# Will this change to a Trainium2 kernel pass its check?

The kernel runs 3 model parts in a row (pe, gru, lumina) on the 8 cores of one Trainium2 chip. It is written with Tile and Bass and kept as a source tree under src/, which a build step joins into one file. The check builds it, runs it in the instruction-level simulator with the race detector on, and compares the outputs with a reference. The source before the change passes.

## The change

~~~diff
--- a/src/common/rope.py
+++ b/src/common/rope.py
@@ -1,23 +1,27 @@
 from src.common.names import ALU, P
 class Tables:
-    def __init__(self, wide, banks):
-        self.wide, self.banks, self.turned, self.copied = wide, banks, {}, {}
-    def add(self, k, angles, out):
-        nc, sb, g = k.nc, k.sb, len(self.copied)
-        n, slot = angles.shape[1], 4 * (g % 2)
-        k.pool.after(k.pe, self.turned.get(g - 2))
-        for h in range(2):
-            src = angles.unsqueeze(3).broadcast_to([P, n, 32, 2])
-            spread = k.pool.mark(nc.gpsimd.tensor_copy(self.wide[:, slot : slot + n, h], src))
-        ps = sb.bank_bf(self.banks[g % 2])
+    def __init__(self, wide, bank):
+        self.wide, self.bank, self.turned, self.copied = wide, bank, 0, 0
+    def add(self, k, jobs):
+        nc, sb = k.nc, k.sb
+        k.pool.after(k.pe, self.turned)
+        for i, (angles, _) in enumerate(jobs):
+            n = angles.shape[1]
+            for h in range(2):
+                src = angles.unsqueeze(3).broadcast_to([P, n, 32, 2])
+                spread = k.pool.mark(nc.gpsimd.tensor_copy(self.wide[:, 4 * i : 4 * i + n, h], src))
         k.pe.after(k.pool, spread)
-        k.pe.after(k.act, self.copied.get(g - 2))
-        for t in range(n):
-            src = self.wide[:, slot + t].rearrange("p h i two -> p (h i two)")
-            inst = nc.tensor.transpose(ps[:, t * P : (t + 1) * P], src, sb.k_ident[:, :])
-        self.turned[g] = k.pe.mark(inst)
-        k.act.after(k.pe, self.turned[g])
-        self.copied[g] = k.act.mark(nc.scalar.copy(out, ps[:, 0 : n * P].rearrange("p (t c b) -> p t c b", c=8, b=16)))
+        k.pe.after(k.act, self.copied)
+        ps = sb.bank_bf(self.bank)
+        for i, (angles, _) in enumerate(jobs):
+            for t in range(angles.shape[1]):
+                src = self.wide[:, 4 * i + t].rearrange("p h i two -> p (h i two)")
+                inst = nc.tensor.transpose(ps[:, (4 * i + t) * P : (4 * i + t + 1) * P], src, sb.k_ident[:, :])
+        self.turned = k.pe.mark(inst)
+        k.act.after(k.pe, self.turned)
+        for i, (angles, out) in enumerate(jobs):
+            cols = ps[:, 4 * i * P : (4 * i + angles.shape[1]) * P]
+            self.copied = k.act.mark(nc.scalar.copy(out, cols.rearrange("p (t c b) -> p t c b", c=8, b=16)))
 class Turn:
     cos = sin = done = turned = None
 def rotate(k, raw, raw_mark, n, cos, sin, bank, bank_free, t1, t2, before, outs, adder):
--- a/src/lumina/enter.py
+++ b/src/lumina/enter.py
@@ -3,7 +3,7 @@
 from src.common.names import ALU, P
 from src.lumina import load, mod
 from src.lumina.config import EPS, KC, SHIFT_A, XC
-BANK_X, BANK_N, BANKS_ANGLES = 5, 6, (4, 7)
+BANK_X, BANK_N, BANK_ANGLES = 5, 6, 7
 def turn(k, rows, mark, bank, out, copier):
     ps = k.sb.bank_bf(bank)[:, 0 : XC * 32]
     k.pe.after(*mark)
@@ -43,10 +43,9 @@
     for line, mark in free:
         k.pe.after(line, mark)
     batch.done(k.pool)
-    tables = rope.Tables(sb.l_angx, BANKS_ANGLES)
-    for i, out in enumerate((sb.l_cosT, sb.l_sinT)):
-        tables.add(k, sb.l_angn[:, i], out[:, :].rearrange("p (c s b) -> p s c b", s=2, b=16))
-    return tables.copied[1]
+    angles = rope.Tables(sb.l_angx, BANK_ANGLES)
+    angles.add(k, [(sb.l_angn[:, i], out[:, :].rearrange("p (c s b) -> p s c b", s=2, b=16)) for i, out in enumerate((sb.l_cosT, sb.l_sinT))])
+    return angles.copied
 def blank(k):
     nc, sb = k.nc, k.sb
     nc.vector.memset(sb.l_qa[64:128, :, :], 0.0)
--- a/src/pe/first.py
+++ b/src/pe/first.py
@@ -3,6 +3,7 @@
 from src.pe.config import CHUNKS, TILES, columns
 LAST = {3: 0, 7: 1, 9: 2}
 ROTATE = {8: 0, 10: 1, 12: 2}
+ANGLES = {6: 0, 9: 1, 11: 2}
 IDLE = {1: 3, 2: 3, 3: 3, 7: 2, 9: 2}
 def blank(k):
     nc, sb = k.nc, k.sb
@@ -15,8 +16,7 @@
     p.blank = blank(k)
     tables.use(k, tables.GATES)
     loads.consts.done(k.pe)
-    jobs = [(sb.pe_angn[:, i, c[0] : c[0] + c[1]], columns(out, c)) for c in CHUNKS for i, out in enumerate((sb.pe_cosT, sb.pe_sinT))]
-    angles = rope.Tables(sb.pe_angx, (4, 5))
+    angles = rope.Tables(sb.pe_angx, project.BANK_SPARE)
     norm.stats(k, n, 0, loads.x[0])
     norm.rows(k, n, 0)
     norm.stats(k, n, 1, loads.x[1])
@@ -30,17 +30,18 @@
             norm.rows(k, n, t)
         if t - 1 < TILES:
             norm.scale(k, n, t - 1)
+            k.pe.after(k.act, angles.copied)
             norm.turn(k, n, t - 1, (0, 1), project.BANK_SPARE, IDLE.get(t - 1, 0))
         if t == 3:
             scaled, bias = project.fold(k, loads.qkv, loads.early)
-        if 5 <= t < 8:
+        i = ANGLES.get(t)
+        if i is not None:
             loads.angles.done(k.pool)
-            angles.add(k, *jobs[2 * t - 10])
-            angles.add(k, *jobs[2 * t - 9])
+            c = CHUNKS[i]
+            angles.add(k, [(sb.pe_angn[:, a, c[0] : c[0] + c[1]], columns(out, c)) for a, out in enumerate((sb.pe_cosT, sb.pe_sinT))])
         i = ROTATE.get(t)
         if i is not None:
-            k.pe.after(k.act, angles.copied[5])
-            project.turn(k, p, i, CHUNKS[i], angles.copied[5], k.dve if i == 2 else k.pool)
+            project.turn(k, p, i, CHUNKS[i], angles.copied, k.dve if i == 2 else k.pool)
             project.values(k, p, i, CHUNKS[i], marks[i][2], bias)
         i = LAST.get(t - 1)
         if i is not None:
~~~

## Review

The diff moves the pe angle transposes to project.BANK_SPARE and reschedules them by a new ANGLES map in src/pe/first.py. This reads the whole of that file from its first line: what is the order of the steps in the loop around the hunk, which marks are used, and what is the last t?

~~~text
$ cat -n src/pe/first.py | sed -n '1,70p'
1	from src.common import rope, tables
2	from src.pe import norm, project
3	from src.pe.config import CHUNKS, TILES, columns
4	LAST = {3: 0, 7: 1, 9: 2}
5	ROTATE = {8: 0, 10: 1, 12: 2}
6	IDLE = {1: 3, 2: 3, 3: 3, 7: 2, 9: 2}
7	def blank(k):
8	    nc, sb = k.nc, k.sb
9	    k.pool.chain(nc.gpsimd.memset(sb.pe_va[:, :, 64:192], 1.0))
10	    k.pool.chain(nc.gpsimd.memset(sb.pe_qa[64:128, :, :], 0.0))
11	    return k.pool.chain(nc.gpsimd.memset(sb.pe_ka[64:128, :, :], 1.0))
12	def run(k, loads):
13	    sb = k.sb
14	    n, p = norm.Norm(), project.Chunks()
15	    p.blank = blank(k)
16	    tables.use(k, tables.GATES)
17	    loads.consts.done(k.pe)
18	    jobs = [(sb.pe_angn[:, i, c[0] : c[0] + c[1]], columns(out, c)) for c in CHUNKS for i, out in enumerate((sb.pe_cosT, sb.pe_sinT))]
19	    angles = rope.Tables(sb.pe_angx, (4, 5))
20	    norm.stats(k, n, 0, loads.x[0])
21	    norm.rows(k, n, 0)
22	    norm.stats(k, n, 1, loads.x[1])
23	    norm.rows(k, n, 1)
24	    norm.scale(k, n, 0)
25	    norm.turn(k, n, 0, (0, 1), project.BANK_SPARE, 10)
26	    marks = {}
27	    for t in range(2, TILES + 3):
28	        if t < TILES:
29	            norm.stats(k, n, t, loads.x[t])
30	            norm.rows(k, n, t)
31	        if t - 1 < TILES:
32	            norm.scale(k, n, t - 1)
33	            norm.turn(k, n, t - 1, (0, 1), project.BANK_SPARE, IDLE.get(t - 1, 0))
34	        if t == 3:
35	            scaled, bias = project.fold(k, loads.qkv, loads.early)
36	        if 5 <= t < 8:
37	            loads.angles.done(k.pool)
38	            angles.add(k, *jobs[2 * t - 10])
39	            angles.add(k, *jobs[2 * t - 9])
40	        i = ROTATE.get(t)
41	        if i is not None:
42	            k.pe.after(k.act, angles.copied[5])
43	            project.turn(k, p, i, CHUNKS[i], angles.copied[5], k.dve if i == 2 else k.pool)
44	            project.values(k, p, i, CHUNKS[i], marks[i][2], bias)
45	        i = LAST.get(t - 1)
46	        if i is not None:
47	            marks[i] = project.products(k, p, i, CHUNKS[i], [(k.act, n.copied[t - 1]), (k.dve, scaled)])
48	            project.raw(k, p, i, CHUNKS[i][3], marks[i])
49	    k.norms, p.last = n, marks[2][2]
50	    return p
~~~

The lines showed the order inside one step: stats and rows, scale, turn with (0, 1) and BANK_SPARE as arguments, fold at t == 3, angles, rotate, then products; t runs from 2 to TILES + 2. BANK_SPARE and the functions turn, values, products and raw come from src/pe/project.py, named in the diff. Which bank is BANK_SPARE, and which of those functions write or wait for it?

~~~text
$ cat -n src/pe/project.py | sed -n '1,80p'
1	from src.common import rope
2	from src.common.names import ACT, ALU, P
3	from src.pe.config import CHUNKS, KC
4	BANK_Q, BANK_K, BANKS_TURN, BANK_V, BANK_SPARE = 2, 3, (4, 5), 6, 7
5	def fold(k, weights, early):
6	    nc, sb = k.nc, k.sb
7	    weights.done(k.pe)
8	    early.done(k.pe)
9	    ps, pv = sb.bank(BANK_Q), sb.bank(BANK_K)[:, 0:P]
10	    for i in range(2):
11	        for c in range(KC):
12	            nc.tensor.matmul(ps[:, i : i + 1], lhsT=sb.w_qkv[:, i, c], rhs=sb.v_ba[:, c : c + 1], start=(c == 0), stop=False)
13	        inst = nc.tensor.matmul(ps[:, i : i + 1], lhsT=sb.v_bqkv[:, i], rhs=sb.k_ones[0:1, 0:1], start=False, stop=True)
14	    qk = k.pe.mark(inst)
15	    for c in range(KC):
16	        nc.tensor.matmul(pv, lhsT=sb.v_ba[:, c : c + 1].broadcast_to([P, P]), rhs=sb.w_qkv[:, 2, c], start=(c == 0), stop=False)
17	    v = k.pe.mark(nc.tensor.matmul(pv, lhsT=sb.k_ones[0:1, :], rhs=sb.v_bqkv[:, 2], start=False, stop=True))
18	    early.done(k.dve)
19	    gains = k.dve.mark(nc.vector.tensor_copy(sb.v_gaf[:, :], sb.v_ga[:, :]))
20	    k.dve.after(k.pe, qk)
21	    nc.vector.tensor_copy(sb.v_cqk[:, :], ps[:, 0:2])
22	    k.act.after(k.pe, v)
23	    bias = k.act.mark(nc.scalar.copy(sb.pe_cvb[:, :], pv))
24	    k.dve.after(k.pe, v)
25	    k.dve.after(k.dve, gains)
26	    for c in range(KC):
27	        inst = nc.vector.tensor_scalar_mul(sb.w_qkv[:, :, c], sb.w_qkv[:, :, c], sb.v_gaf[:, c : c + 1])
28	    return k.dve.mark(inst), bias
29	class Chunks:
30	    def __init__(self):
31	        self.raw, self.turns, self.values = {}, {}, {}
32	def products(k, s, i, chunk, ready):
33	    nc, sb = k.nc, k.sb
34	    _, _, t0, n, _, _ = chunk
35	    for line, mark in ready:
36	        k.pe.after(line, mark)
37	    marks = []
38	    for which, bank in enumerate((BANK_Q, BANK_K)):
39	        ps = sb.bank(bank)[:, 0:n]
40	        k.pe.after(k.act, s.raw.get((i - 1, which)))
41	        for c in range(KC):
42	            inst = nc.tensor.matmul(ps, lhsT=sb.w_qkv[:, which, c], rhs=sb.pe_hT[:, c, t0 : t0 + n], start=(c == 0), stop=(c == KC - 1))
43	        marks.append(k.pe.mark(inst))
44	    ps = sb.bank(BANK_V)[:, 0:n]
45	    k.pe.after(k.dve, s.values.get(i - 1))
46	    for t in range(n // P):
47	        for c in range(KC):
48	            at = t0 + t * P
49	            inst = nc.tensor.matmul(ps[:, t * P : (t + 1) * P], lhsT=sb.pe_hT[:, c, at : at + P], rhs=sb.w_qkv[:, 2, c], start=(c == 0), stop=(c == KC - 1))
50	    marks.append(k.pe.mark(inst))
51	    return marks
52	def raw(k, s, i, n, marks):
53	    for which, bank in enumerate((BANK_Q, BANK_K)):
54	        k.act.after(k.pe, marks[which])
55	        before = s.turns.get((i - 1, which))
56	        if before:
57	            k.act.after(k.pool, before.cos)
58	        s.raw[i, which] = k.act.mark(
59	            k.nc.scalar.activation(out=k.sb.pe_qb[:, which, 0:n], in_=k.sb.bank(bank)[:, 0:n], func=ACT.Identity, bias=k.sb.v_cqk[:, which : which + 1], scale=1.0)
60	        )
61	def turn(k, s, i, chunk, tables, adder):
62	    sb = k.sb
63	    _, _, t0, n, _, _ = chunk
64	    cols = slice(t0, t0 + n)
65	    k.pool.after(k.act, tables)
66	    k.dve.after(k.act, tables)
67	    for which, dst in enumerate((sb.pe_qa, sb.pe_ka)):
68	        outs = [(slice(0, 64), dst[0:64, 0, cols]), (slice(64, 128), dst[0:64, 1, cols])]
69	        before = s.turns.get((i - 1, which))
70	        s.turns[i, which] = rope.rotate(
71	            k, sb.pe_qb[:, which, 0:n], (k.act, s.raw[i, which]), n, sb.pe_cosT[:, cols], sb.pe_sinT[:, cols], BANKS_TURN[which],
72	            (k.dve, before.sin if before else None), sb.pe_t1[:, which, 0:n], sb.pe_t2[:, which, 0:n], before, outs, adder,
73	        )
74	def values(k, s, i, chunk, mark, bias):
75	    nc, sb = k.nc, k.sb
76	    _, _, t0, n, _, _ = chunk
77	    ps = sb.bank(BANK_V)[:, 0:n].rearrange("p (t f) -> p t f", f=P)
78	    a, tiles = t0 // P, n // P
79	    k.dve.after(k.pe, mark)
80	    k.dve.after(k.act, bias)
~~~

BANK_SPARE is bank 7; the turn in src/pe/project.py uses banks 4 and 5, fold uses 2 and 3, products adds 6. Another user of bank 7 shown so far is norm.turn in src/pe/first.py. What does norm.turn in src/pe/norm.py write to bank 7, what reads it, and what happens for the IDLE count?

~~~text
$ cat -n src/pe/norm.py | sed -n '1,75p'
1	from src.common import consts
2	from src.common.warm import warm
3	from src.common.names import ALU, P
4	from src.pe.config import CHUNKS, EPS, KC
5	class Norm:
6	    def __init__(self):
7	        self.stats, self.roots, self.rows, self.turned, self.copied = {}, {}, {}, {}, {}
8	def stats(k, s, t, x_batch):
9	    nc, sb, slot = k.nc, k.sb, t % 3
10	    x = sb.pe_x[:, t]
11	    x_batch.done(k.dve)
12	    nc.vector.bn_stats(sb.v_st[:, slot, 0], x[:, 0:512])
13	    m = k.dve.mark(nc.vector.bn_stats(sb.v_st[:, slot, 1], x[:, 512:1024]))
14	    k.dve.after(k.dve, m)
15	    s.stats[t] = k.dve.mark(nc.vector.bn_aggr(sb.v_mv[:, slot], sb.v_st[:, slot].rearrange("p a b -> p (a b)")))
16	def rows(k, s, t):
17	    nc, sb, slot = k.nc, k.sb, t % 3
18	    rs = sb.v_rs[:, slot : slot + 1]
19	    k.pool.after(k.dve, s.stats[t])
20	    k.pool.chain(nc.gpsimd.tensor_scalar_add(rs, sb.v_mv[:, slot, 1:2], EPS))
21	    s.roots[t] = k.pool.mark(consts.inverse_root(k, rs, 1))
22	def scale(k, s, t):
23	    nc, sb, slot = k.nc, k.sb, t % 3
24	    k.dve.after(k.pool, s.roots[t])
25	    k.dve.after(k.dve, s.stats[t])
26	    k.dve.after(k.pe, s.turned.get(t - 4))
27	    s.rows[t] = k.dve.mark(
28	        nc.vector.tensor_scalar(out=sb.pe_hn[:, t % 4], in0=sb.pe_x[:, t], scalar1=sb.v_mv[:, slot, 0:1], scalar2=sb.v_rs[:, slot : slot + 1], op0=ALU.subtract, op1=ALU.mult)
29	    )
30	def turn(k, s, t, banks, spare, idle):
31	    nc, sb, bank = k.nc, k.sb, banks[t % 2]
32	    ps = sb.bank_bf(bank).rearrange("p (k t) -> p k t", k=KC)
33	    warm(k, spare, idle)
34	    k.pe.after(k.dve, s.rows[t])
35	    k.pe.after(k.act, s.copied.get(t - 2))
36	    for c in range(KC):
37	        inst = nc.tensor.transpose(ps[:, c], sb.pe_hn[:, t % 4, c:1024:KC], sb.k_ident[:, :])
38	    s.turned[t] = k.pe.mark(inst)
39	    first, blocks, at, n, _, _ = CHUNKS[min(t // 4, 2)]
40	    dst = sb.pe_hT[:, :, at : at + n].rearrange("p k (c i b) -> p k i c b", c=8, i=blocks)[:, :, t - first]
41	    k.act.after(k.pe, s.turned[t])
42	    s.copied[t] = k.act.mark(nc.scalar.copy(dst, ps.rearrange("p k (c b) -> p k c b", b=16)))
~~~

Bank 7 is BANK_SPARE from the printed src/pe/project.py line 4; the chunk and tile sizes and columns come from src/pe/config.py, imported in src/pe/first.py line 3. What are TILES, the fields of CHUNKS and columns, and thus how many angle tiles each job has?

~~~text
$ grep -rnE . src/pe/config.py
1:from src.common.names import CORES, P
2:TOKENS, WIDTH, HIDDEN = 1280, 1024, 4096
3:KC = WIDTH // P
4:HEAD = 64
5:TILES = TOKENS // P
6:OWN = TOKENS // CORES
7:SLOTS = 16
8:EPS = 1e-5
9:SCALE = 0.125
10:CHUNKS = ((0, 4, 0, 512, 64, 0), (4, 4, 512, 512, 64, 64), (8, 2, 1024, 256, 32, 128))
11:def columns(ap, chunk):
12:    _, blocks, at, n, _, _ = chunk
13:    return ap[:, at : at + n].rearrange("p (c i b) -> p i c b", c=CORES, i=blocks)
~~~

Each job has at most 4 tiles and TILES is 10, so t ends at 12; norm.turn hands bank 7 to warm at t 2, 3, 4, 8 and 10, and the changed loop has no wait for the t == 11 copies in a later warm. From the diff's BANK_SPARE and angle tiles: who else in src/ names the spare bank, warm, or pe_angx, pe_angn, l_angx, l_angn?

~~~text
$ grep -rnE 'BANK_SPARE|warm\(|(pe|l)_ang[xn]|\bBANKS?_?[A-Z]*.* = .*7|\(7\)|bank(_bf)?\(7|BANK_ANGLES|BANKS_ANGLES' src
src/pe/first.py:18:    jobs = [(sb.pe_angn[:, i, c[0] : c[0] + c[1]], columns(out, c)) for c in CHUNKS for i, out in enumerate((sb.pe_cosT, sb.pe_sinT))]
src/pe/first.py:19:    angles = rope.Tables(sb.pe_angx, (4, 5))
src/pe/first.py:25:    norm.turn(k, n, 0, (0, 1), project.BANK_SPARE, 10)
src/pe/first.py:33:            norm.turn(k, n, t - 1, (0, 1), project.BANK_SPARE, IDLE.get(t - 1, 0))
src/pe/norm.py:33:    warm(k, spare, idle)
src/pe/layer.py:39:    k.cols = vectors.turn(k, loads.late, project.BANK_SPARE)
src/pe/layer.py:42:    warm(k, 5, 12)
src/pe/layer.py:51:            warm(k, 6, 8)
src/pe/mlp.py:6:BANKS = (0, 1, 2, 3, 6, 7, 4, 5)
src/pe/mlp.py:7:BANKS_ROWS = (4, 7)
src/pe/project.py:4:BANK_Q, BANK_K, BANKS_TURN, BANK_V, BANK_SPARE = 2, 3, (4, 5), 6, 7
src/pe/plan.py:25:    ("pe_angn", A0 + 52224, (P, 2, 10, 32), BF, "start", "qkv"),
src/pe/plan.py:26:    ("pe_angx", W_DN + 43008, (P, 8, 2, 32, 2), BF, "start", "qkv"),
src/pe/attention.py:5:BANKS_MAX, BANKS_SCORE, BANKS_OUT = (0, 2), (4, 5), (6, 7)
src/pe/load.py:9:        batch.load(k.nc.scalar, k.sb.pe_angn[:, i], k.ins[name][:, :].rearrange("(t p) d -> p t d", p=128))
src/gru/steps.py:5:BANKS_A, BANKS_B, BANK_SPARE = (0, 1), (2, 3), 7
src/gru/steps.py:89:            warm(k, BANK_SPARE, 9)
src/common/warm.py:1:def warm(k, bank, count):
src/lumina/output.py:6:BANKS, BANK_SUM, BANKS_NORM, BANK_SPARE = (0, 1, 2, 6), 7, (3, 4), 5
src/lumina/output.py:25:    warm(k, BANK_SPARE, 20)
src/lumina/output.py:39:        lambda i: warm(k, BANK_SPARE, (4, 6)[i]),
src/lumina/output.py:44:    warm(k, BANK_SPARE, 16)
src/lumina/layer.py:4:BANK_SPARE = 7
src/lumina/layer.py:24:    warm(k, BANK_SPARE, 8)
src/lumina/mlp.py:4:BANKS_GATE, BANKS_UP, BANKS_DOWN, BANK_SUM, BANK_ROWS = (0, 2), (1, 6), (3, 4, 5, 7), 0, 1
src/lumina/project.py:4:BANKS_MEAN, BANKS_V = (3, 4, 5), (6, 7)
src/lumina/plan.py:26:    ("l_angx", W0 + 84480, (P, 8, 2, 32, 2), BF, "gru", "gru"),
src/lumina/plan.py:27:    ("l_angn", W0 + 86528, (P, 2, 2, 32), BF, "gru", "gru"),
src/lumina/mod.py:4:BANK = 7
src/lumina/enter.py:6:BANK_X, BANK_N, BANKS_ANGLES = 5, 6, (4, 7)
src/lumina/enter.py:46:    tables = rope.Tables(sb.l_angx, BANKS_ANGLES)
src/lumina/enter.py:48:        tables.add(k, sb.l_angn[:, i], out[:, :].rearrange("p (c s b) -> p s c b", s=2, b=16))
src/lumina/attention.py:4:BANKS_MAX, BANK_ROWS, BANKS_SCORE, BANKS_OUT = (3, 4, 5), (6, 7), (0, 1, 2), (3, 4, 5)
src/lumina/load.py:22:        batch.load(k.nc.gpsimd, k.sb.l_angn[:, i], k.ins[name][:, :].rearrange("(t p) d -> p t d", p=128))
~~~

The grep showed that src/pe/layer.py line 39 hands BANK_SPARE to vectors.turn, and that src/pe/mlp.py and src/pe/attention.py use bank 7 as well. At t == 12 pool and dve wait for the t == 11 copies (src/pe/project.py lines 65 and 66); the loop lines read so far show no tensor-engine wait for them. What stands between the end of first.run and vectors.turn in src/pe/layer.py, and what waits on angles.copied there?

~~~text
$ cat -n src/pe/layer.py | sed -n '1,75p'
1	from src.common import consts, tables, vectors
2	from src.common.lines import Batch
3	from src.common.warm import warm
4	from src.gru import layer as gru_layer
5	from src.lumina import layer as lumina_layer
6	from src.lumina import load as lumina_load
7	from src.lumina import mod
8	from src.pe import attention, first, load, mlp, output, project
9	from src.pe.config import TILES
10	class Loads:
11	    def __init__(self, k):
12	        tc = k.tc
13	        self.early, self.late, self.consts, self.qkv = (Batch(tc, n) for n in ("early", "late", "consts", "qkv"))
14	        self.angles, self.own = Batch(tc, "angles"), Batch(tc, "own")
15	        self.x = [Batch(tc, f"x{t}") for t in range(TILES)]
16	def start(k):
17	    loads = Loads(k)
18	    load.x_tiles(k, loads.x)
19	    consts.load(k, loads.consts)
20	    load.projection_weights(k, loads.qkv)
21	    vectors.load_early(k, loads.early)
22	    load.angles(k, loads.angles)
23	    vectors.load_late(k, loads.late)
24	    return loads
25	def run(k):
26	    nc, sb = k.nc, k.sb
27	    loads = start(k)
28	    loads.x[TILES - 1].done(k.sp)
29	    for key, out, in_ in (*load.output_weights(k), *load.up_weights(k), *load.down_weights(k)[:4]):
30	        k.stream.push(key, out, in_)
31	    projected = first.run(k, loads)
32	    for which in range(2):
33	        k.sp.after(projected.turns[2, which].adder, projected.turns[2, which].done)
34	    load.own_rows(k, loads.own)
35	    for key, out, in_ in load.down_weights(k)[4:]:
36	        k.stream.push(key, out, in_, [(k.dve, k.norms.rows[TILES - 1])])
37	    for key, out, in_ in lumina_load.mod_weights(k)[:1]:
38	        k.stream.push(key, out, in_, [(k.pe, projected.last)])
39	    k.cols = vectors.turn(k, loads.late, project.BANK_SPARE)
40	    silu = mod.condition(k, (k.pool, k.cols))
41	    s = attention.run(k, projected)
42	    warm(k, 5, 12)
43	    x_mark = output.own_transposed(k, loads.own, (2, 3), (s.max_ring.read[s.max_ring.count - 1],) * 2)
44	    for key, out, in_ in lumina_load.mod_weights(k)[1:]:
45	        k.stream.push(key, out, in_, [(k.dve, x_mark)])
46	    def idle(i):
47	        if i == 0:
48	            k.pe.after(k.dve, s.divided[2, 1])
49	            k.mod = mod.columns(k, silu, 0, 9)
50	        else:
51	            warm(k, 6, 8)
52	            mod.send(k, k.mod)
53	    h2 = output.run(k, x_mark, s, idle)
54	    tables.use(k, tables.GELU)
55	    act, x2_mark = mlp.up(k, h2)
56	    tables.use(k, tables.GATES)
57	    for line in (k.act, k.dve):
58	        k.x.departed(line, k.x.sent)
59	    gru_layer.prefetch(k)
60	    lumina_layer.prefetch_early(k)
61	    entry = gru_layer.Entry(k, gru_layer.small_loads(k, [(k.pe, k.wo_done)]))
62	    return mlp.down(k, act, x2_mark, entry.chunk), entry
~~~

src/pe/layer.py line 39 passes BANK_SPARE to vectors.turn, and that name leads to the file of that module under src/common. What does vectors.turn wait for on the tensor engine before it writes bank 7?

~~~text
$ grep -rnE . src/common/vectors.py
1:from src.common.names import ALU, BF, F32, P
2:LIST = (
3:    ("pe_b_o", 8), ("pe_ls_a", 8), ("pe_g_m", 8), ("pe_b_m", 8), ("pe_b_down", 8), ("pe_ls_m", 8), ("pe_b_up", 32),
4:    ("lumina_b_mod", 9), ("lumina_cond", 12),
5:)
6:HEADS = (("lumina_gq", "lumina_g_qn", "lumina_g_qn"), ("lumina_gk", "lumina_g_kn", "lumina_g_kn"), ("lumina_gqk", "lumina_g_qn", "lumina_g_kn"))
7:COL, _n = {}, 0
8:for _name, _rows in LIST:
9:    COL[_name] = (_n, _rows)
10:    _n += _rows
11:for _name, _a, _b in HEADS:
12:    COL[_name] = (_n, 1)
13:    _n += 1
14:N_ALL = _n
15:ROWS = (
16:    ("v_rows", 1792, (P, P), BF, "start", "att"),
17:    ("v_cols", 2048, (P, P), F32, "start", "end"),
18:    ("v_bols", 2560, (P, 8), F32, "start", "end"),
19:    ("v_bdls", 2592, (P, 8), F32, "start", "end"),
20:    ("v_ba", 2624, (P, 8), BF, "start", "end"),
21:    ("v_ga", 1536, (P, 8), BF, "start", "end"),
22:    ("v_gaf", 1568, (P, 8), F32, "start", "end"),
23:    ("v_cqk", 2656, (P, 2), F32, "start", "end"),
24:    ("v_st", 1600, (P, 3, 2, 6), F32, "start", "end"),
25:    ("v_mv", 1760, (P, 3, 2), F32, "start", "end"),
26:    ("v_rs", 3840, (P, 3), F32, "start", "end"),
27:)
28:def col(k, name, i=0, count=1):
29:    at, rows = COL[name]
30:    assert i + count <= rows
31:    return k.sb.v_cols[:, at + i : at + i + count]
32:def rows_of(ap):
33:    flat = ap[:, :].flatten() if len(ap.shape) == 2 else ap[:]
34:    return flat.rearrange("(r p) -> r p", p=P)
35:def load_early(k, batch):
36:    sb, ins, engine = k.sb, k.ins, k.nc.scalar
37:    batch.load(engine, sb.v_ga[:, :], ins["pe_g_a"][:].rearrange("(p c) -> p c", c=8))
38:    batch.load(engine, sb.v_ba[:, :], ins["pe_b_a"][:].rearrange("(p c) -> p c", c=8))
39:    for i, name in enumerate(("pe_b_q", "pe_b_k", "pe_b_v")):
40:        batch.load(engine, sb.v_bqkv[:, i], ins[name][:].rearrange("(r p) -> r p", r=1))
(57 lines in all)
~~~

src/pe/layer.py lines 32 and 33 make sp wait for the third rotation, and line 39 calls vectors.turn on bank 7 after first.run (line 31); the rest of src/common/vectors.py was not shown beyond line 40. What does its turn write on bank 7, and which waits precede that write on the tensor engine?

~~~text
$ cat -n src/common/vectors.py | sed -n '40,57p'
40	        batch.load(engine, sb.v_bqkv[:, i], ins[name][:].rearrange("(r p) -> r p", r=1))
41	def load_late(k, batch):
42	    ins, engine = k.ins, k.nc.sync
43	    for name, n in LIST:
44	        batch.load(engine, k.sb.v_rows[COL[name][0] : COL[name][0] + n, :], rows_of(ins[name]))
45	    for name, a, b in HEADS:
46	        at = COL[name][0]
47	        for i, src in enumerate((a, b)):
48	            batch.load(engine, k.sb.v_rows[at : at + 1, 64 * i : 64 * i + 64], ins[src][:].rearrange("(r p) -> r p", r=1))
49	def turn(k, batch, bank):
50	    nc, sb = k.nc, k.sb
51	    n = N_ALL
52	    ps = sb.bank_bf(bank)[:, 0:n]
53	    batch.done(k.pe)
54	    k.act.after(k.pe, k.pe.mark(nc.tensor.transpose(ps, sb.v_rows[0:n, :], sb.k_ident[0:n, 0:n])))
55	    k.pool.after(k.act, k.act.mark(nc.scalar.copy(sb.v_cols[:, 0:n], ps)))
56	    nc.gpsimd.tensor_mul(sb.v_bols[:, :], col(k, "pe_b_o", 0, 8), col(k, "pe_ls_a", 0, 8))
57	    return k.pool.chain(nc.gpsimd.tensor_mul(sb.v_bdls[:, :], col(k, "pe_b_down", 0, 8), col(k, "pe_ls_m", 0, 8)))
~~~

The printed src/pe/project.py hands the rotation to rope.rotate at line 70, a function named in the diff as well, and the third rotation follows the third angle copies. Which engine waits on which inside rotate, and does the tensor engine wait there for anything that follows angles.copied?

~~~text
$ cat -n src/common/rope.py | sed -n '1,60p'
1	from src.common.names import ALU, P
2	class Tables:
3	    def __init__(self, wide, banks):
4	        self.wide, self.banks, self.turned, self.copied = wide, banks, {}, {}
5	    def add(self, k, angles, out):
6	        nc, sb, g = k.nc, k.sb, len(self.copied)
7	        n, slot = angles.shape[1], 4 * (g % 2)
8	        k.pool.after(k.pe, self.turned.get(g - 2))
9	        for h in range(2):
10	            src = angles.unsqueeze(3).broadcast_to([P, n, 32, 2])
11	            spread = k.pool.mark(nc.gpsimd.tensor_copy(self.wide[:, slot : slot + n, h], src))
12	        ps = sb.bank_bf(self.banks[g % 2])
13	        k.pe.after(k.pool, spread)
14	        k.pe.after(k.act, self.copied.get(g - 2))
15	        for t in range(n):
16	            src = self.wide[:, slot + t].rearrange("p h i two -> p (h i two)")
17	            inst = nc.tensor.transpose(ps[:, t * P : (t + 1) * P], src, sb.k_ident[:, :])
18	        self.turned[g] = k.pe.mark(inst)
19	        k.act.after(k.pe, self.turned[g])
20	        self.copied[g] = k.act.mark(nc.scalar.copy(out, ps[:, 0 : n * P].rearrange("p (t c b) -> p t c b", c=8, b=16)))
21	class Turn:
22	    cos = sin = done = turned = None
23	def rotate(k, raw, raw_mark, n, cos, sin, bank, bank_free, t1, t2, before, outs, adder):
24	    nc, sb, r = k.nc, k.sb, Turn()
25	    r.adder = adder
26	    ps = sb.bank(bank)[:, 0:n]
27	    for line in (k.pe, k.pool):
28	        line.after(*raw_mark)
29	    k.pe.after(*bank_free)
30	    r.turned = k.pe.mark(nc.tensor.matmul(ps, lhsT=sb.k_turn[:, :], rhs=raw, start=True, stop=True))
31	    if before:
32	        k.pool.after(before.adder, before.done)
33	        k.dve.after(before.adder, before.done)
34	    r.cos = k.pool.mark(nc.gpsimd.tensor_mul(t1, raw, cos))
35	    k.dve.after(k.pe, r.turned)
36	    r.sin = k.dve.mark(nc.vector.tensor_mul(t2, ps, sin))
37	    adder.after(k.pool, r.cos)
38	    adder.after(k.dve, r.sin)
39	    for rows, dst in outs:
40	        inst = adder.e.tensor_tensor(out=dst, in0=t1[rows], in1=t2[rows], op=ALU.add)
41	        r.done = k.pool.chain(inst) if adder is k.pool else k.dve.mark(inst)
42	    return r
~~~

vectors.turn waits on the tensor engine for the late batch at line 53 and then transposes into columns 0 to N_ALL - 1 of bank 7; rotate waits there for raw_mark and bank_free, not for the tables. src/pe/layer.py line 2 names src/common/lines.py: do after, mark and Batch.done add any other order, and is a 0 mark taken?

~~~text
$ cat -n src/common/lines.py | sed -n '1,80p'
1	class Line:
2	    def __init__(self, tc, engine, name):
3	        self.e, self.name = engine, name
4	        self.sem = tc.alloc_semaphore(f"line_{name}")
5	        self.n = 0
6	        self.seen = {}
7	    def mark(self, inst):
8	        inst.then_inc(self.sem, 1)
9	        self.n += 1
10	        return self.n
11	    def chain(self, inst):
12	        value = self.mark(inst)
13	        self.after(self, value)
14	        return value
15	    def after(self, line, value):
16	        if value and self.seen.get(line.name, 0) < value:
17	            self.e.wait_ge(line.sem, value)
18	            self.seen[line.name] = value
19	class Batch:
20	    def __init__(self, tc, name):
21	        self.name, self.sem, self.n = name, tc.alloc_semaphore(f"batch_{name}"), 0
22	    def load(self, engine, out, in_):
23	        engine.dma_start(out=out, in_=in_).then_inc(self.sem, 16)
24	        self.n += 16
25	        return self
26	    def done(self, line):
27	        if line.seen.get(self.name, 0) < self.n:
28	            line.e.wait_ge(self.sem, self.n)
29	            line.seen[self.name] = self.n
~~~

The printed src/pe/project.py stopped at line 80 inside values, which runs after the third rotation and before vectors.turn; the grep put pe_angx and pe_angn in src/pe/plan.py. Does the rest of values give the tensor engine any wait that would order it after the t == 11 angle copies?

~~~text
$ cat -n src/pe/project.py | sed -n '74,100p'
74	def values(k, s, i, chunk, mark, bias):
75	    nc, sb = k.nc, k.sb
76	    _, _, t0, n, _, _ = chunk
77	    ps = sb.bank(BANK_V)[:, 0:n].rearrange("p (t f) -> p t f", f=P)
78	    a, tiles = t0 // P, n // P
79	    k.dve.after(k.pe, mark)
80	    k.dve.after(k.act, bias)
81	    for h, at in ((0, 0), (1, 192)):
82	        add = sb.pe_cvb[:, 64 * h : 64 * h + 64].unsqueeze(1).broadcast_to([P, tiles, 64])
83	        inst = nc.vector.tensor_tensor(out=sb.pe_va[:, a : a + tiles, at : at + 64], in0=ps[:, :, 64 * h : 64 * h + 64], in1=add, op=ALU.add)
84	    s.values[i] = k.dve.mark(inst)
~~~

Line.after skips a 0 or already seen mark and otherwise waits on one counter; Batch.done adds a DMA wait, and values waits on dve, so these lines give the tensor engine no wait for the t == 11 copies. The grep put pe_angn and pe_angx at src/pe/plan.py lines 25 and 26: which tensors share their bytes and in which phases, now that the third job runs later?

~~~text
$ cat -n src/pe/plan.py | sed -n '1,64p'
1	from src.common.names import BF, F32, P
2	W_QKV, W_O, W_UP, W_DN, A0 = 4096, 10240, 26624, 92160, 157696
3	X_TILES = W_DN + 45056
4	DN_HEAD = 16
5	ROWS = (
6	    ("w_qkv", W_QKV, (P, 3, 8, P), BF, "start", "qkv"),
7	    ("w_o", W_O, (P, 8, 1024), BF, "start", "wo"),
8	    ("w_up", W_UP, (P, 8, 8, 512), BF, "start", "up"),
9	    ("w_dn", W_DN, (P, DN_HEAD, 1024), BF, "start", "down"),
10	    ("w_dn_tail", W_DN + DN_HEAD * 2048, (P, 32 - DN_HEAD, 1024), BF, "att", "down"),
11	    ("pe_x", X_TILES, (P, 10, 1024), BF, "start", "qkv"),
12	    ("pe_hT", A0, (P, 8, 1280), BF, "start", "qkv"),
13	    ("pe_hn", W_DN + 32768, (P, 4, 1024), BF, "start", "qkv"),
14	    ("pe_qb", A0 + 24576, (P, 2, 512), BF, "start", "qkv"),
15	    ("pe_t1", A0 + 26624, (P, 2, 512), BF, "start", "qkv"),
16	    ("pe_t2", W_DN + 40960, (P, 2, 512), BF, "start", "qkv"),
17	    ("pe_cvb", A0 + 28672, (P, P), F32, "start", "qkv"),
18	    ("pe_qa", A0 + 29184, (P, 2, 1280), BF, "start", "att"),
19	    ("pe_ka", A0 + 34304, (P, 2, 1280), BF, "start", "att"),
20	    ("pe_va", A0 + 39424, (P, 10, 256), BF, "start", "att"),
21	    ("pe_cosT", A0 + 44544, (P, 1280), BF, "start", "qkv"),
22	    ("pe_sinT", A0 + 47104, (P, 1280), BF, "start", "qkv"),
23	    ("pe_mixall", A0 + 49664, (P, 8, 160), BF, "start", "wo"),
24	    ("v_bqkv", A0 + 53504, (1, 3, P), BF, "start", "qkv"),
25	    ("pe_angn", A0 + 52224, (P, 2, 10, 32), BF, "start", "qkv"),
26	    ("pe_angx", W_DN + 43008, (P, 8, 2, 32, 2), BF, "start", "qkv"),
27	    ("pe_PT0", A0, (P, 10, 512), BF, "att", "att"),
28	    ("pe_PT1", A0 + 10240, (P, 10, 512), BF, "att", "att"),
29	    ("pe_m2", A0 + 20480, (P, 2, 4, 2), F32, "att", "att"),
30	    ("pe_m1", A0 + 20608, (P, 2, 4), F32, "att", "att"),
31	    ("pe_ln", A0 + 20672, (P, 512), F32, "att", "att"),
32	    ("pe_rl", A0 + 22720, (P, 512), F32, "att", "att"),
33	    ("pe_mix", A0 + 24768, (P, 8, 160), BF, "att", "wo"),
34	    ("pe_xo", A0 + 44544, (P, 2, 1024), BF, "att", "att"),
35	    ("pe_xT", A0 + 52224, (P, 8, 160), BF, "att", "wo"),
36	    ("pe_x2", A0, (P, 8, 160), F32, "wo", "down"),
37	    ("pe_x2b", A0 + 5120, (P, 8, 160), BF, "wo", "wo"),
38	    ("pe_c", A0 + 7680, (P, 8, 160), F32, "wo", "wo"),
39	    ("pe_sq", A0 + 12800, (P, 8, 160), BF, "wo", "wo"),
40	    ("pe_h2", A0 + 15360, (P, 8, 160), BF, "wo", "up"),
41	    ("pe_rstd", A0 + 17920, (P, 2, 160), F32, "wo", "wo"),
42	    ("pe_hid", A0 + 29184, (P, 32, 160), BF, "up", "down"),
43	    ("pe_y0", A0 + 19200, (P, 8, 160), BF, "down", "gru_out"),
44	    ("pe_y0n", A0 + 21760, (P, 2, 1024), BF, "down", "gru"),
45	)
~~~

src/pe/plan.py showed that w_dn_tail, from W_DN + 32768, covers pe_t2 and pe_angx, and that pe_xT begins at the offset of pe_angn, A0 + 52224; both later tensors begin in phase att. The stream's engine was not read, so that order stays open. Does the check report the bank 7 overwrite by vectors.turn, which nothing read orders after the last angle copies?

## Verdict

1. The change moves the pe angle transposes from banks 4 and 5 to bank 7 and the third job from t == 7 to t == 11.
2. Before, bank 7 held warm and vectors.turn in the pe lines read; src/pe/first.py line 42 ordered the tensor engine after copied[5] before banks 4 and 5 were reused.
3. Now the wait on angles.copied stands before norm.turn, which runs while t - 1 < 10. It covers warm at t == 8 and 10. The third job's copies come at t == 11, after the last norm.turn.
4. At t == 12 rotate makes the tensor engine wait for raw (set at t == 10, before those copies on act) and for the previous chunk's sin. Tables are awaited on pool and dve, and values waits on dve.
5. Next, src/pe/layer.py line 39 calls vectors.turn on bank 7. Its transpose (line 54) waits for the late batch. N_ALL is 48 + 32 + 9 + 12 + 3 = 104, so it writes columns 0 to 103; the third cosine copy reads columns 0 to 255. This write lost its order against that read.
6. Wide slots: add waits for turned before rewriting; closed. Wait cycles: Line.after takes marks already issued and skips 0; closed for these lines. Lumina: both jobs share bank 7 in disjoint columns, and the last copy's mark covers both; earlier readers of bank 7 were not read, so open.
7. pe_angx against w_dn_tail: sp waits for the third rotation, but the stream's engine was not read; open, less likely. Step 5 weighs most.

Forecast: data race.

## The check

~~~text
tile_stack_pe_gru_lumina.py: 44 modules, 1703 lines
E   concourse.bass_interp.WorkerRaceCondition: Worker process crashed during simulation: 1 (exit code 1), 2 (exit code 1), 3 (exit code 1), 4 (exit code 1), 5 (exit code 1), 6 (exit code 1), 7 (exit code 1), 8 (exit code 1)
E   Worker 1 raised bass_rust.PsumBankConflict: PSUM bank conflict (core 0): Activation READ(psum_banks) and the earlier PE WRITE(psum_banks) both use PSUM bank 7, partitions 0-31, and nothing orders them: the earlier instruction is PE instruction #285 and engine Activation is only synchronized with PE instructions through #282. Two engines may not access one 2048-byte PSUM bank within the same 32-partition quadrant at the same time, reads included and whether or not their bytes overlap (here partitions 0-127 on PE and 0-127 on Activation): the bank is one single-ported RAM per partition and the hardware does not arbitrate. On trn2 the NEFF runs to completion and NRT reports TRAINIUM_NC_ERROR_TYPE_PSUM_COLLISION (NRT_EXEC_COMPLETED_WITH_ERR, code 1004), a colliding read can return corrupted data and a colliding Activation or DVE write is mostly dropped; measured for every pairing of a PE write, an Activation read or write and a DVE read or write in one block, clean across quadrants and across banks. Order the two with a semaphore wait, or put them on different banks. (neuron-cc's sch
E   Prior Instruction I-877 :  PE Matmult wait:S[batch_late]>=240 out=[dt.bfloat16@psum_banks_set+7168:[[8192, 128], [1, 104]]] in=[dt.bfloat16@timed_kernel/k_mats_101_set:[[512, 104], [1, 104]], dt.bfloat16@timed_kernel/v_rows_105_set:[[128, 104], [1, 128]]] start_tensor_calc=True stop_tensor_calc=True is_transpose=True tile_size=(128, 128) tile_position=(0, 0)  update:S[line_pe]++1 layer=timed_kernel
E   Current Instruction I-836 : ACT TensorCopy wait:S[line_pe]>=28 out=[dt.bfloat16@timed_kernel/pe_cosT_131_set+1024:[[1280, 128], [16, 2], [32, 8], [1, 16]]] in=[dt.bfloat16@psum_banks_set+7168:[[8192, 128], [1, 256]]]  update:S[line_act]++1 layer=timed_kernel
E   Prior WRITE AP: PhysicalAccessPattern(ap=[[8192, 128], [1, 104]], offset=7168, dtype=dt.bfloat16, dynamic_ap_info=None, memref='psum_banks', memsetref='psum_banks_set', shape_register=None, bass_ap=None)
E   Current READ AP: PhysicalAccessPattern(ap=[[8192, 128], [1, 256]], offset=7168, dtype=dt.bfloat16, dynamic_ap_info=None, memref='psum_banks', memsetref='psum_banks_set', shape_register=None, bass_ap=None)
E   Prior Instruction Traceback:
E     File "test_sim_stack_pe_gru_lumina.py", line 1161, in test_tile_stack_pe_gru_lumina
E       _rtest()
E     File "test_sim_stack_pe_gru_lumina.py", line 867, in test_tile_stack_pe_gru_lumina
E       _ret = tile_stack_pe_gru_lumina_kernel(tc, ins, outs)
E     File "src/main.py:35, in tile_stack_pe_gru_lumina_kernel
E       schedule__run(k)
E     File "src/schedule.py:12, in schedule__run
E       y, entry = pe_layer__run(k)
E     File "src/pe/layer.py:39, in pe_layer__run
E       k.cols = common_vectors__turn(k, loads.late, pe_project__BANK_SPARE)
E     File "src/common/vectors.py:54, in common_vectors__turn
E       k.act.after(k.pe, k.pe.mark(nc.tensor.transpose(ps, sb.v_rows[0:n, :], sb.k_ident[0:n, 0:n])))
E   Current Instruction Traceback:
E     File "test_sim_stack_pe_gru_lumina.py", line 1161, in test_tile_stack_pe_gru_lumina
E       _rtest()
E     File "test_sim_stack_pe_gru_lumina.py", line 867, in test_tile_stack_pe_gru_lumina
E       _ret = tile_stack_pe_gru_lumina_kernel(tc, ins, outs)
E     File "src/main.py:35, in tile_stack_pe_gru_lumina_kernel
E       schedule__run(k)
E     File "src/schedule.py:12, in schedule__run
E       y, entry = pe_layer__run(k)
E     File "src/pe/layer.py:31, in pe_layer__run
E       projected = pe_first__run(k, loads)
E     File "src/pe/first.py:41, in pe_first__run
E       angles.add(k, [(sb.pe_angn[:, a, c[0] : c[0] + c[1]], pe_config__columns(out, c)) for a, out in enumerate((sb.pe_cosT, sb.pe_sinT))])
E     File "src/common/rope.py:24, in add
E       self.copied = k.act.mark(nc.scalar.copy(out, cols.rearrange("p (t c b) -> p t c b", c=8, b=16)))
E   (The other workers' errors are in this exception's `raised`, and on stderr.)
1 failed
~~~

## Finding the cause

The check showed the bank 7 conflict that the last question asked about: vectors.turn writes while the third cosine copy of the pe angles may still read. The message also forbids unordered accesses of two engines to one bank within the same 32-partition quadrant, whether or not their bytes overlap, so the changed lumina path counts too. Which waits stand before the angle transposes on bank 7 in src/lumina/enter.py?

~~~text
$ cat -n src/lumina/enter.py | sed -n '1,75p'
1	from src.common import consts, norm, rope
2	from src.common.lines import Batch
3	from src.common.names import ALU, P
4	from src.lumina import load, mod
5	from src.lumina.config import EPS, KC, SHIFT_A, XC
6	BANK_X, BANK_N, BANK_ANGLES = 5, 6, 7
7	def turn(k, rows, mark, bank, out, copier):
8	    ps = k.sb.bank_bf(bank)[:, 0 : XC * 32]
9	    k.pe.after(*mark)
10	    for c in range(XC):
11	        inst = k.nc.tensor.transpose(ps[:, c * 32 : (c + 1) * 32], rows[:, c * P : (c + 1) * P], k.sb.k_ident[0:32, 0:32])
12	    copier.after(k.pe, k.pe.mark(inst))
13	    copy = k.nc.scalar.copy if copier is k.act else k.nc.vector.tensor_copy
14	    return copier.mark(copy(out.rearrange("p c t -> p (c t)"), ps))
15	def norm_and_send(k, g, rows_mark, behind):
16	    nc, sb = k.nc, k.sb
17	    y = sb.g_y1[0:32, 1]
18	    k.dve.after(k.act, rows_mark)
19	    for i in range(2):
20	        inst = nc.vector.bn_stats(sb.v_st[0:32, 0, i], y[:, 384 * i : 384 * i + 384])
21	    k.dve.chain(inst)
22	    stats = k.dve.mark(nc.vector.bn_aggr(sb.v_mv[0:32, 0], sb.v_st[0:32, 0].rearrange("p a b -> p (a b)")))
23	    rs = sb.v_rs[0:32, 0:1]
24	    k.pool.after(k.dve, stats)
25	    k.pool.chain(nc.gpsimd.tensor_scalar_add(rs, sb.v_mv[0:32, 0, 1:2], EPS))
26	    root = k.pool.mark(consts.inverse_root(k, rs, 1, 32))
27	    k.dve.after(k.pool, root)
28	    k.dve.after(k.dve, stats)
29	    n = k.dve.mark(nc.vector.tensor_scalar(out=sb.l_n[0:32, :], in0=y, scalar1=sb.v_mv[0:32, 0, 0:1], scalar2=rs, op0=ALU.subtract, op1=ALU.mult))
30	    k.pe.after(k.act, g.heads[6])
31	    k.pe.after(k.dve, g.tails[6])
32	    x = turn(k, y, (k.act, rows_mark), BANK_X, sb.l_xT[:, :, :], k.act)
33	    k.pool.after(k.dve, turn(k, sb.l_n[0:32, :], (k.dve, n), BANK_N, sb.l_nT[:, :, :], k.dve))
34	    k.x.gather("nall", sb.l_nall[:, :, :, :].rearrange("p r c t -> p r (c t)"), sb.l_nT[:, :, :].rearrange("p c t -> p (c t)"), (k.pool, behind))
35	    return x
36	def load_angles(k):
37	    batch = Batch(k.tc, "l_angles")
38	    k.pool.after(k.pe, k.down_done)
39	    load.angles(k, batch)
40	    return batch
41	def tables(k, batch, free):
42	    sb = k.sb
43	    for line, mark in free:
44	        k.pe.after(line, mark)
45	    batch.done(k.pool)
46	    angles = rope.Tables(sb.l_angx, BANK_ANGLES)
47	    angles.add(k, [(sb.l_angn[:, i], out[:, :].rearrange("p (c s b) -> p s c b", s=2, b=16)) for i, out in enumerate((sb.l_cosT, sb.l_sinT))])
48	    return angles.copied
49	def blank(k):
50	    nc, sb = k.nc, k.sb
51	    nc.vector.memset(sb.l_qa[64:128, :, :], 0.0)
52	    nc.vector.memset(sb.l_ka[64:128, :, :], 1.0)
53	    return k.dve.mark(nc.vector.memset(sb.l_va[:, :, :, :], 1.0))
54	def spread(k, gains):
55	    sb, marks = k.sb, []
56	    k.act.after(k.dve, gains)
57	    k.dve.after(k.dve, gains)
58	    for line in (k.dve, k.act):
59	        k.x.arrived(line, "nall")
60	    for c in range(KC):
61	        dst = sb.l_hT[:, c].rearrange("p (r t) -> p r t", t=32)
62	        line = (k.dve, k.act)[c % 2]
63	        marks.append((line, norm.affine(k, line, dst, sb.l_nall[:, :, c % XC], sb.l_g1[:, c : c + 1], mod.vector(k, SHIFT_A, c))))
64	    return marks
~~~

The message offers a semaphore wait or different banks; a tensor-engine wait on angles.copied between the third job and vectors.turn would be the first of these, and src/pe/first.py names that mark in the diff. The order of the stream against pe_angx was left open. Where in the changed src/ is angles.copied used, and where is the stream defined and bound to an engine?

~~~text
$ grep -rnE 'angles\.copied|self\.copied|class Stream|k\.stream =|stream = |Stream\(|enter\.tables|angles\(k|k\.sp\.after|\.done\(k\.sp\)' src
src/main.py:18:        self.stream, self.x = Stream(tc, self.sp), Exchange(tc, nc)
src/pe/first.py:33:            k.pe.after(k.act, angles.copied)
src/pe/first.py:44:            project.turn(k, p, i, CHUNKS[i], angles.copied, k.dve if i == 2 else k.pool)
src/pe/norm.py:7:        self.stats, self.roots, self.rows, self.turned, self.copied = {}, {}, {}, {}, {}
src/pe/layer.py:22:    load.angles(k, loads.angles)
src/pe/layer.py:28:    loads.x[TILES - 1].done(k.sp)
src/pe/layer.py:33:        k.sp.after(projected.turns[2, which].adder, projected.turns[2, which].done)
src/pe/load.py:7:def angles(k, batch):
src/gru/steps.py:9:        self.sig_z, self.mul_n, self.copied, self.turned, self.heads, self.tails = {}, {}, {}, {}, {}, {}
src/common/stream.py:2:class Stream:
src/common/rope.py:4:        self.wide, self.bank, self.turned, self.copied = wide, bank, 0, 0
src/common/rope.py:14:        k.pe.after(k.act, self.copied)
src/common/rope.py:24:            self.copied = k.act.mark(nc.scalar.copy(out, cols.rearrange("p (t c b) -> p t c b", c=8, b=16)))
src/lumina/layer.py:13:        self.k, self.batch, self.angles = k, enter.load_angles(k), None
src/lumina/layer.py:15:        self.angles = enter.tables(self.k, self.batch, first)
src/lumina/enter.py:36:def load_angles(k):
src/lumina/enter.py:39:    load.angles(k, batch)
src/lumina/enter.py:48:    return angles.copied
src/lumina/load.py:20:def angles(k, batch):
~~~

src/pe/first.py line 33 holds the only printed tensor-engine wait on angles.copied outside add, and src/main.py line 18 binds the stream to sp. enter.tables takes tensor-engine waits from the argument free, passed in src/lumina/layer.py line 15. What is in that argument, and does anything stand between the lumina angle copies and the warm on bank 7 at line 24?

~~~text
$ cat -n src/lumina/layer.py | sed -n '1,50p'
1	from src.common import tables
2	from src.common.warm import warm
3	from src.lumina import attention, enter, load, mlp, mod, output, project
4	BANK_SPARE = 7
5	def prefetch_early(k):
6	    for key, out, in_ in load.projection_weights(k):
7	        k.stream.push(key, out, in_, [(k.pe, k.up_done[7])])
8	def prefetch_late(k):
9	    for key, out, in_ in load.mlp_weights(k):
10	        k.stream.push(key, out, in_, [(k.pe, k.down_done)])
11	class Beside:
12	    def __init__(self, k):
13	        self.k, self.batch, self.angles = k, enter.load_angles(k), None
14	    def turn_angles(self, first):
15	        self.angles = enter.tables(self.k, self.batch, first)
16	        self.k.pe.after(self.k.act, self.angles)
17	    def calls(self, first):
18	        free = []
19	        return [lambda: free.extend(first()), lambda: self.turn_angles(free)]
20	def heads(k, early, angles, x, y1):
21	    sb = k.sb
22	    y1.send(k, 0, 64, sb.g_y1[0:64, 0], (k.act, early()))
23	    ones = enter.blank(k)
24	    warm(k, BANK_SPARE, 8)
25	    h = enter.spread(k, mod.gains(k))
26	    turns, v = project.run(k, h, angles, ones)
27	    return output.partials(k, attention.run(k, turns, v))
28	def tail(k, x):
29	    x2 = output.finish(k, x)
30	    tables.use(k, tables.SILU)
31	    return mlp.run(k, x2, k.x.sent)
~~~

The grep put class Stream in src/common/stream.py and its engine as sp in src/main.py; src/pe/layer.py lines 32 and 33 make sp wait for the third rotation. Does push or the issue of a load go through that same sp engine after those waits, so that w_dn_tail cannot overtake the third read of pe_angx?

~~~text
$ cat -n src/common/stream.py | sed -n '1,40p'
1	LANES = 6
2	class Stream:
3	    def __init__(self, tc, sp):
4	        self.sp = sp
5	        self.sems = [tc.alloc_semaphore(f"stream_{i}") for i in range(LANES)]
6	        self.count = 0
7	        self.at = {}
8	    def push(self, key, out, in_, free=()):
9	        i, lane = self.count, self.count % LANES
10	        if i >= LANES:
11	            self.sp.e.wait_ge(self.sems[lane], 16 * (i // LANES))
12	        for line, mark in free:
13	            self.sp.after(line, mark)
14	        self.sp.e.dma_start(out=out, in_=in_).then_inc(self.sems[lane], 16)
15	        self.at[key] = i
16	        self.count += 1
17	    def wait(self, line, key):
18	        i = self.at[key]
19	        lane, value = i % LANES, 16 * (i // LANES + 1)
20	        name = f"stream_{lane}"
21	        if line.seen.get(name, 0) < value:
22	            line.e.wait_ge(self.sems[lane], value)
23	            line.seen[name] = value
~~~

The marks in free come from the caller of the object at src/lumina/layer.py line 15, and src/gru/steps.py names BANK_SPARE 7 for its warm at line 89. Where in src/ are lumina's angles waited for?

~~~text
$ grep -rnE 'entry\.chunk|Entry\(|\.angles|Angles|first\(' src
src/pe/first.py:39:            loads.angles.done(k.pool)
src/pe/layer.py:14:        self.angles, self.own = Batch(tc, "angles"), Batch(tc, "own")
src/pe/layer.py:22:    load.angles(k, loads.angles)
src/pe/layer.py:61:    entry = gru_layer.Entry(k, gru_layer.small_loads(k, [(k.pe, k.wo_done)]))
src/pe/layer.py:62:    return mlp.down(k, act, x2_mark, entry.chunk), entry
src/schedule.py:26:        lumina.heads(k, early, beside.angles, x, y1)
src/lumina/layer.py:13:        self.k, self.batch, self.angles = k, enter.load_angles(k), None
src/lumina/layer.py:15:        self.angles = enter.tables(self.k, self.batch, first)
src/lumina/layer.py:16:        self.k.pe.after(self.k.act, self.angles)
src/lumina/layer.py:19:        return [lambda: free.extend(first()), lambda: self.turn_angles(free)]
src/lumina/enter.py:39:    load.angles(k, batch)
~~~

The stream issues on sp after the waits of src/pe/layer.py lines 32 and 33, so the tail load of w_dn_tail follows the third rotation. In src/lumina/layer.py line 16 the tensor engine waits for the lumina copies before later bank 7 work. Does a like wait at the end of the pe loop cure the conflict, with no other one behind it?

The message names ACT instruction I-836, the cosine copy of the third job (src/common/rope.py line 24, from src/pe/first.py line 41), reading bank 7, and PE instruction I-877, the v_rows transpose of src/common/vectors.py line 54, writing columns 0 to 103 of that bank; I-877 waits for batch_late alone. The change moved the angles to BANK_SPARE and took out the tensor engine's wait for copied[5] ahead of project.turn. The wait now stands ahead of norm.turn, which last runs at t == 10, while the third job runs at t == 11. At t == 12 rotate waits for raw of t == 10 and the earlier sin, so vectors.turn, called at src/pe/layer.py line 39, can overtake the copies.

~~~diff
--- a/src/pe/first.py
+++ b/src/pe/first.py
@@ -47,6 +47,7 @@
         if i is not None:
             marks[i] = project.products(k, p, i, CHUNKS[i], [(k.act, n.copied[t - 1]), (k.dve, scaled)])
             project.raw(k, p, i, CHUNKS[i][3], marks[i])
+    k.pe.after(k.act, angles.copied)
     k.norms, p.last = n, marks[2][2]
     return p
 
~~~

The check likely passes: the tensor engine waits for both copies of the third job before vectors.turn writes bank 7, and the mark was issued earlier, so no cycle of waits arises. The remaining risk is an earlier bank 7 reader in lumina that the waits in free do not cover.

~~~text
tile_stack_pe_gru_lumina.py: 44 modules, 1704 lines
Relative error of output 0 in the simulator: 2.944e-03
Relative error of output 1 in the simulator: 3.911e-03
Relative error of output 2 in the simulator: 4.379e-03
1 passed
~~~

## Why

The change puts the pe angle transposes on bank 7 and runs the third job at t == 11. In the changed src/pe/first.py the tensor engine's wait on angles.copied stands ahead of norm.turn, which last runs at t == 10. At src/pe/layer.py line 39 vectors.turn then transposes v_rows into bank 7, and nothing orders that write with the activation engine's copy from bank 7 into pe_cosT; the check reported PsumBankConflict. With one tensor-engine wait on angles.copied added after the loop, the check passed. The runs do not separate the move to bank 7 from the move to t == 11.

In these runs, the changed version without a tensor-engine wait for the last pe angle copy before vectors.turn failed, and the two versions with such a wait passed, the source before with its angles on banks 4 and 5.

Read before the verdict: src/pe/first.py:1-70, src/pe/project.py:1-80, src/pe/norm.py:1-75, src/pe/layer.py:1-75, src/common/vectors.py:40-57, src/common/rope.py:1-60, src/common/lines.py:1-80, src/pe/project.py:74-100, src/pe/plan.py:1-64.
